# Will this change to a Trainium2 kernel pass its check?

The kernel runs 3 model parts in a row (glmedge, zamba, falcon3) on the 8 cores of one Trainium2 chip. It is written with Tile and Bass and kept as a source tree under src/, which a build step joins into one file. The check builds it, runs it in the instruction-level simulator with the race detector on, and compares the outputs with a reference. The source before the change passes.

## The change

~~~diff
--- a/src/glmedge/finish.py
+++ b/src/glmedge/finish.py
@@ -8,7 +8,7 @@
         g.all_x2 = k.arena.tile(X2, [P, TILES, OWN], BF16, "x2")
     x2 = g.x2[i] = g.all_x2[:, i, :]
     k.nc.vector.tensor_tensor(x2, total, g.x1[i][:], ALU.add)
-    yield (1500, 1500, 3500)[i]
+    yield (1500, 5000, 2500)[i]
     send_turned(k, i, x2, k.vectors.own("g_a_zamba"))
     if i == TILES - 1:
         yield k.exchange.left(("b", i)) + 3000
--- a/src/zamba/chain.py
+++ b/src/zamba/chain.py
@@ -1,13 +1,15 @@
 from src.zamba.conv import convolve_states, convolve_values
-from src.zamba.decay import fades, step_sizes
+from src.zamba.decay import begin_steps, fades, step_sizes
 from src.zamba.link import links
 from src.zamba.mix import mix, values_by_token
 from src.zamba.out import turn_gated
 def decays_and_links(k, z, i):
     while i and i - 1 not in z.gated:
         yield 300
+    begin_steps(k, z, i)
+    yield 2500
     steps = step_sizes(k, z, i)
-    yield 4500
+    yield 2500
     fades(k, z, i, steps)
     yield 1000
     convolve_states(k, z, i)
--- a/src/zamba/decay.py
+++ b/src/zamba/decay.py
@@ -1,20 +1,21 @@
 from src.common.types import ACT, ALU, BF16, F32, P
 from src.zamba.config import HEADS
 from src.zamba.plan import DECAYS, FADE, STEPS
-def step_sizes(k, z, i):
+def begin_steps(k, z, i):
     nc = k.nc
-    x, e, dt = z.small(0, "dt_x"), z.small(1, "dt_e"), z.small(2 + i % 2, "dt")
+    x, e = z.x[i], z.e[i] = z.small(0, "dt_x"), z.small(1, "dt_e")
     nc.vector.scalar_tensor_tensor(x[:], z.steps[i], z.factor[i][:], z.bias, ALU.mult, ALU.add)
     nc.scalar.activation(e[:], x[:], ACT.Abs)
     k.tables.exp(e[:], e[:], scale=-1.0)
     k.tables.log(e[:], e[:], bias=1.0)
-    nc.vector.scalar_tensor_tensor(dt[:], x[:], 0.0, e[:], ALU.max, ALU.add)
-    log = z.small(4, "log_decay", BF16)
+def step_sizes(k, z, i):
+    nc = k.nc
+    dt, log = z.dt[i], z.log[i] = z.small(2 + i % 2, "dt"), z.small(4, "log_decay", BF16)
+    nc.vector.scalar_tensor_tensor(dt[:], z.x[i][:], 0.0, z.e[i][:], ALU.max, ALU.add)
     nc.vector.tensor_tensor(log[:], dt[:], z.rate, ALU.mult)
     steps = k.arena.tile(STEPS, [P, HEADS, P], BF16, "steps", i)
     later = k.consts.upto[:].unsqueeze(1).to_broadcast([P, HEADS, P])
     nc.vector.tensor_tensor(steps[:], later, log[:].unsqueeze(2).to_broadcast([P, HEADS, P]), ALU.mult)
-    z.dt[i], z.log[i] = dt, log
     return steps
 def fades(k, z, i, steps):
     nc, c = k.nc, k.consts
--- a/src/zamba/finish.py
+++ b/src/zamba/finish.py
@@ -6,9 +6,10 @@
 def finish(k, z, i, x2):
     nc = k.nc
     yield k.exchange.left(("a", i)) + (0, 3000, 0)[i] + 1500
+    factor = z.end_factor(i)
+    rstd_of_parts(k, factor[:], sums(k.exchange.a[i][:]), ALL_CHANNELS, EPS)
+    yield 1500
     total = add_parts(k, k.exchange.a[i][:])
-    factor = z.stat(3)
-    rstd_of_parts(k, factor[:], sums(k.exchange.a[i][:]), ALL_CHANNELS, EPS)
     if i == 0:
         z.all_x3 = k.arena.tile(X3, [P, TILES, OWN], BF16, "x3")
     x3 = z.x3[i] = z.all_x3[:, i, :]
--- a/src/zamba/inproj.py
+++ b/src/zamba/inproj.py
@@ -7,6 +7,7 @@
     nc = k.nc
     factor = z.factor[i] = z.stat(i)
     rstd_of_parts(k, factor[:], sums(k.exchange.b[i][:]), WIDTH, EPS)
+    yield 2500
     diagonal = k.arena.tile(DIAGONAL, [P, 2, P], BF16, "diagonal", i)
     nc.vector.tensor_scalar_mul(diagonal[:, 0, :], k.consts.ident[:], factor[:])
     nc.vector.scalar_tensor_tensor(diagonal[:, 1, :], k.consts.ident[:], factor[:], diagonal[:, 0, :], ALU.mult, ALU.subtract)
--- a/src/zamba/plan.py
+++ b/src/zamba/plan.py
@@ -4,7 +4,7 @@
 from src.common.types import ALU, BF16, F32, KT, P, TILES, TOKENS, WIDTH
 from src.zamba.config import ALL_CHANNELS, CHANNELS, GROUPS, HEADS, NAME, STATE, TAPS
 WZ, WVAL, WBC, WDT, WO = Place("zin", 0), Place("zin", 16384), Place("zin", 32768), Place("zin", 36864), Place("qkv", 0)
-SKIP = Place("const", 3936)
+SKIP, FACTORS = Place("const", 3936), Place("const", 4064, 32, TILES)
 U, INTER, TAPS_D, SKIP_D = (Place("temp_b", at) for at in (0, 3872, 14592, 19712))
 VAL_T, GATED = Place("temp_b", 4896), Place("temp_b", 4896)
 PUT, GET = Place("temp_b", 5920, 256, TILES), Place("temp_b", 6688)
@@ -17,12 +17,14 @@
     def __init__(self, k):
         self.k, self.w = k, k.of(NAME)
         self.put, self.get, self.decayed, self.factor, self.silu_z, self.dt, self.log = {}, {}, {}, {}, {}, {}, {}
-        self.fade, self.decays, self.cross, self.row, self.steps, self.u_bank, self.val_t, self.gated, self.mix_t = {}, {}, {}, {}, {}, {}, {}, {}, {}
+        self.fade, self.decays, self.cross, self.row, self.x, self.e, self.steps, self.u_bank, self.val_t, self.gated, self.mix_t = ({} for _ in range(11))
         self.x3 = {}
     def small(self, n, name, dtype=F32):
         return self.k.arena.tile(SMALL, [P, HEADS], dtype, name, n)
     def stat(self, n):
         return self.k.arena.tile(STATS, [P, 1], F32, "zstat", n)
+    def end_factor(self, i):
+        return self.k.arena.tile(FACTORS, [P, 1], F32, "end_factor", i)
     def parts(self, rank):
         group = rank // 2 * STATE
         starts = (rank * CHANNELS, ALL_CHANNELS + group, ALL_CHANNELS + GROUPS * STATE + group)
~~~

## Review

The diff adds FACTORS at "const" 4064 with step 32, and moves dt_x and dt_e across a yield while they sit in SMALL. Where do SMALL, STATS, SKIP and the other "const" and small places of src/zamba/plan.py lie, and with what strides?

~~~text
$ cat -n src/zamba/plan.py | sed -n '1,75p'
1	from concourse import bass
2	from src.common.arena import Place
3	from src.common.stream import Weight
4	from src.common.types import ALU, BF16, F32, KT, P, TILES, TOKENS, WIDTH
5	from src.zamba.config import ALL_CHANNELS, CHANNELS, GROUPS, HEADS, NAME, STATE, TAPS
6	WZ, WVAL, WBC, WDT, WO = Place("zin", 0), Place("zin", 16384), Place("zin", 32768), Place("zin", 36864), Place("qkv", 0)
7	SKIP = Place("const", 3936)
8	U, INTER, TAPS_D, SKIP_D = (Place("temp_b", at) for at in (0, 3872, 14592, 19712))
9	VAL_T, GATED = Place("temp_b", 4896), Place("temp_b", 4896)
10	PUT, GET = Place("temp_b", 5920, 256, TILES), Place("temp_b", 6688)
11	VAL_DT, MIX_T, DECAYED = Place("temp_b", 6944), Place("temp_b", 6944), Place("temp_b", 7968, 1024, 2)
12	STEPS, FADE, CROSS = Place("temp_b", 10016), Place("temp_b", 10016), Place("temp_b", 12064)
13	FACTOR_ROW, DIAGONAL, DECAYS = Place("temp_b", 12832, 512, 2), Place("temp_b", 13856), Place("temp_b", 14368)
14	SILU_Z, SMALL, STATS = Place("temp_b", 20736, 1024, 2), Place("temp_b", 22784, 32, 5), Place("temp_b", 14464, 32, 4)
15	TILES_U = CHANNELS // P + 1
16	class Zamba:
17	    def __init__(self, k):
18	        self.k, self.w = k, k.of(NAME)
19	        self.put, self.get, self.decayed, self.factor, self.silu_z, self.dt, self.log = {}, {}, {}, {}, {}, {}, {}
20	        self.fade, self.decays, self.cross, self.row, self.steps, self.u_bank, self.val_t, self.gated, self.mix_t = {}, {}, {}, {}, {}, {}, {}, {}, {}
21	        self.x3 = {}
22	    def small(self, n, name, dtype=F32):
23	        return self.k.arena.tile(SMALL, [P, HEADS], dtype, name, n)
24	    def stat(self, n):
25	        return self.k.arena.tile(STATS, [P, 1], F32, "zstat", n)
26	    def parts(self, rank):
27	        group = rank // 2 * STATE
28	        starts = (rank * CHANNELS, ALL_CHANNELS + group, ALL_CHANNELS + GROUPS * STATE + group)
29	        return [bass.ds(start, width) for start, width in zip(starts, (CHANNELS, STATE, STATE))]
30	    def load_vectors(self):
31	        w, v = self.w, self.k.vectors
32	        v.pair("g_a_zamba", w["g_a"])
33	        v.column("g_o", w["g_o"].rearrange("(n c) -> n c", c=P))
34	        def rows(view):
35	            values, put, get = (w["taps"][:, columns] for columns in self.parts(self.k.early_rank))
36	            for m in range(TILES_U - 1):
37	                yield view[TAPS * m : TAPS * m + TAPS, :], values[:, m * P : m * P + P]
38	            yield view[TAPS * m + TAPS :, :STATE], put
39	            yield view[TAPS * m + TAPS :, STATE:], get
40	        v.columns("taps", TAPS * TILES_U, rows)
41	        for name in ("dt_bias", "a_log", "skip"):
42	            v.spread(name, w[name][:])
43	    def make_constants(self):
44	        k, nc, v = self.k, self.k.nc, self.k.vectors
45	        self.bias, self.rate = v.on_all("dt_bias"), v.on_all("a_log")
46	        k.tables.exp(self.rate, self.rate)
47	        nc.vector.tensor_scalar_mul(self.rate, self.rate, -1.0)
48	        skip = k.arena.tile(SKIP, [P, CHANNELS // P], F32, "skip")
49	        for half in range(2):
50	            rows = slice(half * STATE, half * STATE + STATE)
51	            nc.vector.tensor_copy(skip[rows, :], v.on_all("skip")[rows, half::2])
52	        self.skip_d = self._diagonals(SKIP_D, skip[:], "skip_d")
53	        self.taps_d = self._diagonals(TAPS_D, v["taps"], "taps_d")
54	    def start(self):
55	        self.u = self.k.arena.tile(U, [P, TILES_U, TAPS - 1 + TOKENS], BF16, "u")
56	        self.k.nc.vector.memset(self.u[:, :, : TAPS - 1], 0.0)
57	    def _diagonals(self, place, columns, name):
58	        n = columns.shape[1]
59	        out = self.k.arena.tile(place, [P, n, P], BF16, name)
60	        ident = self.k.consts.ident[:].unsqueeze(1).to_broadcast([P, n, P])
61	        self.k.nc.gpsimd.tensor_tensor(out[:], ident, columns.unsqueeze(2).to_broadcast([P, n, P]), ALU.mult)
62	        return out
63	    def load_weights(self):
64	        k, w, add = self.k, self.w, self.k.stream.add
65	        self.wz, self.wval = (Weight(k, at, name, WIDTH, CHANNELS, 2, "pair") for at, name in ((WZ, "wz"), (WVAL, "wval")))
66	        self.wdt = k.arena.tile(WDT, [P, KT, HEADS], BF16, "wdt")
67	        self.wbc = k.arena.tile(WBC, [P, KT, 2 * STATE], BF16, "wbc")
68	        values, put, get = (w["w_u"][:, columns] for columns in self.parts(k.rank))
69	        rows, tiles = "(r p j) c -> p r j c", "p (r j) c -> p r j c"
70	        both = ((put, slice(0, STATE)), (get, slice(STATE, 2 * STATE)))
71	        by_j = lambda t, order, j: t.rearrange(order, j=2, **({"p": P} if order == rows else {}))[:, :, j]
72	        add("states", self.wdt, *((by_j(self.wdt[:], tiles, j), by_j(w["w_dt"], rows, j)) for j in range(2)))
73	        add("states", self.wbc, *((by_j(self.wbc[:, :, at], tiles, j), by_j(source, rows, j)) for source, at in both for j in range(2)))
74	        for tile, (dst, src) in self.wval.loads(values):
75	            add("values", tile, *((dst[:, :, j], src[:, :, j]) for j in range(2)))
~~~

SMALL starts at 22784 of "temp_b" with step 32, five slots shared by every token tile; SKIP is at "const" 3936 and its tile is CHANNELS // P F32 wide. Following FACTORS = Place("const", 4064, 32, TILES) from the diff: which other places lie in "const", how large is that region, and what are TILES, CHANNELS and P?

~~~text
$ grep -rnE '"const"|const=|^TILES|^TOKENS|TILES, |CHANNELS.* = |^HEADS|HEADS.* = |^P\b.* = |class Place|def (pad|tile|claim|free)' src
src/main.py:16:def tile_stack_glmedge_zamba_falcon3_kernel(tc, ins, outs):
src/common/arena.py:13:    "const": 4288,
src/common/arena.py:20:class Place(NamedTuple):
src/common/arena.py:41:    def tile(self, place, shape, dtype, name, i=0):
src/common/stream.py:57:    def tiles_of(self, first, last):
src/common/consts.py:4:AT = {name: Place("const", 256 * i) for i, name in enumerate(("ident", "upto", "after", "ones", "hide"))}
src/common/consts.py:5:EPSILONS = Place("const", 256 * len(AT))
src/common/vectors.py:4:RAW, TURNED, ROW, SPREAD = Place("const", 1344), Place("const", 1600), Place("const", 1728), Place("const", 2304)
src/common/vectors.py:5:PAIRS_RAW, PAIRS = Place("const", 4160), Place("const", 4192)
src/common/exchange.py:2:from src.common.types import BF16, CORES, F32, OWN, P, TILES, U16
src/common/exchange.py:20:        self.staged = [nc.dram_tensor(f"staged_{i}", [P, CORES, tiles, OWN], BF16) for i, tiles in enumerate((TILES, TILES - 1))]
src/common/types.py:6:P = 128
src/common/types.py:7:TOKENS = 384
src/common/types.py:8:TILES = 3
src/zamba/config.py:3:HEADS, HEAD, STATE = 8, 64, 64
src/zamba/config.py:4:CHANNELS = HEADS * HEAD
src/zamba/config.py:5:ALL_CHANNELS, GROUPS = 4096, 4
src/zamba/plan.py:4:from src.common.types import ALU, BF16, F32, KT, P, TILES, TOKENS, WIDTH
src/zamba/plan.py:7:SKIP = Place("const", 3936)
src/zamba/plan.py:15:TILES_U = CHANNELS // P + 1
src/zamba/finish.py:13:        z.all_x3 = k.arena.tile(X3, [P, TILES, OWN], BF16, "x3")
src/glmedge/config.py:3:HEADS, HEAD = 2, 128
src/glmedge/mlp.py:6:from src.common.types import ACT, ALU, BF16, CORES, KT, OWN, P, TILES, WIDTH
src/glmedge/plan.py:4:from src.common.types import BF16, F32, KT, OWN, P, TILES, WIDTH
src/glmedge/plan.py:9:COS, SIN, GAIN, GAIN_RAW = (Place("const", at) for at in (3456, 3648, 3840, 3904))
src/glmedge/plan.py:10:STATS, FACTORS = Place("temp_b", 14080, 32, 16), Place("const", 4064, 32, TILES)
src/glmedge/plan.py:21:        self.x_own = tile(X_OWN, [P, TILES, OWN], BF16, "x_own")
src/glmedge/plan.py:26:        self.cos, self.sin = tile(COS, [P, TILES, 32], BF16, "cos"), tile(SIN, [P, TILES, 32], BF16, "sin")
src/glmedge/finish.py:8:        g.all_x2 = k.arena.tile(X2, [P, TILES, OWN], BF16, "x2")
src/glmedge/finish.py:15:        k.root.collect(0, TILES, g.all_x2[:])
src/falcon3/config.py:3:BATCH, HEADS, HEAD, CACHE = 16, 2, 256, 256
src/falcon3/plan.py:7:SEL, SEL_X, BY_ROW = Place("const", 3968), Place("const", 4000), Place("const", 4224)
src/falcon3/plan.py:19:    def tile(self, place, shape, dtype, name):
~~~

src/glmedge/plan.py line 10 places FACTORS at the same "const" 4064 with step 32, so end_factor shares bytes with a glmedge tile; src/falcon3/plan.py line 7 puts SEL_X at 4000, and CHANNELS and P make skip 4 columns. How does src/common/arena.py line 41 order or refuse a tile that lies over a live one?

~~~text
$ cat -n src/common/arena.py | sed -n '1,75p'
1	from typing import NamedTuple
2	from concourse.bass import MemoryType
3	from src.common.types import BF16, F32, P
4	REGIONS = {
5	    "gate_up": 49152,
6	    "down": 24576,
7	    "qkv": 16384,
8	    "wo": 8192,
9	    "zin": 37120,
10	    "ring_a": 3 * 4128,
11	    "ring_b": 3 * 4128,
12	    "small_x": 1024,
13	    "const": 4288,
14	    "resid": 6784,
15	    "partial": 2 * 4128,
16	    "temp_a": 9216,
17	    "temp_b": 23072,
18	}
19	BANK = 2048
20	class Place(NamedTuple):
21	    region: str
22	    offset: int
23	    size: int = 0
24	    copies: int = 1
25	    def at(self, i):
26	        return START[self.region] + self.offset + (i % self.copies) * self.size
27	def starts():
28	    at, out = 0, {}
29	    for name, size in REGIONS.items():
30	        assert size % 32 == 0, name
31	        out[name] = at
32	        at += size
33	    return out
34	START = starts()
35	class Arena:
36	    MAIN, SIDE, SINGLE = (0, 2), (4,), (6, 7)
37	    def __init__(self, tc, stack):
38	        self.sbuf = stack.enter_context(tc.sbuf_pool(name="arena", bufs=1))
39	        self.psum = stack.enter_context(tc.psum_pool(name="banks", bufs=1))
40	        self.turn = {self.MAIN: 0, self.SIDE: 0, self.SINGLE: 0}
41	    def tile(self, place, shape, dtype, name, i=0):
42	        width = 4 if dtype == F32 else 2
43	        for n in shape[1:]:
44	            width *= n
45	        end = place.offset + (place.size * place.copies if place.size else width)
46	        assert end <= REGIONS[place.region] and (not place.size or width <= place.size), (name, end, width)
47	        return self.sbuf.tile(list(shape), dtype, name=f"{name}_{i}", offset=place.at(i))
48	    def _banks(self, name, slots, size, dtype):
49	        self.turn[slots] += 1
50	        at = slots[(self.turn[slots] - 1) % len(slots)] * BANK
51	        return self.psum.tile([P, size // (4 if dtype == F32 else 2)], dtype, name=name, offset=at)
52	    def pair(self, name):
53	        self.turn[self.MAIN] += 1
54	        at = self.MAIN[(self.turn[self.MAIN] - 1) % len(self.MAIN)]
55	        return [self.psum.tile([P, 512], F32, name=f"{name}_{n}", offset=(at + n) * BANK) for n in range(2)]
56	    def main(self, n, name):
57	        return self.psum.tile([P, 512], F32, name=name, offset=n * BANK)
58	    def wide(self, name):
59	        return self._banks(name, self.SIDE, 2 * BANK, F32)
60	    def single(self, name, dtype=F32):
61	        return self._banks(name, self.SINGLE, BANK, dtype)
~~~

Arena.tile checks the region size and, for a place with a size, that the tile fits in it, and passes a fixed offset to sbuf.tile, so sharing is left to Tile's pool. Hazards named: end_factor over glmedge FACTORS and SEL_X; dt_x, dt_e and dt crossing yields; reordered engine streams and PSUM banks. From the diff's chain.py hunk, which generator order and which gates does src/zamba/chain.py set around begin_steps?

~~~text
$ cat -n src/zamba/chain.py | sed -n '1,60p'
1	from src.zamba.conv import convolve_states, convolve_values
2	from src.zamba.decay import fades, step_sizes
3	from src.zamba.link import links
4	from src.zamba.mix import mix, values_by_token
5	from src.zamba.out import turn_gated
6	def decays_and_links(k, z, i):
7	    while i and i - 1 not in z.gated:
8	        yield 300
9	    steps = step_sizes(k, z, i)
10	    yield 4500
11	    fades(k, z, i, steps)
12	    yield 1000
13	    convolve_states(k, z, i)
14	    yield 2500
15	    links(k, z, i)
16	def values_and_mix(k, z, i):
17	    yield 1200
18	    convolve_values(k, z, i)
19	    yield 1500
20	    with_dt = values_by_token(k, z, i)
21	    yield 1200
22	    while i not in z.silu_z:
23	        yield 300
24	    mix(k, z, i, with_dt)
25	    yield 2000
26	    turn_gated(k, z, i)
~~~

chain.py lines 7-15 let the decays branch wait only for i - 1 in z.gated, while lines 17-24 of values_and_mix wait only for silu_z; the diff delays dt by 2500 and links by 500. From those names: where are both generators, inproj and finish started, and where are dt, log, gated, silu_z, cross and factor written and read in src/?

~~~text
$ grep -rnE 'decays_and_links|values_and_mix|inproj|project_|z\.(dt|log|gated|silu_z|cross|factor|steps|row|decays|fade)\b|z\.(stat|small)\(|FACTORS|end_factor|g\.factor|\.x2\[|SEL_X|schedule' src
src/main.py:2:from src import schedule
src/main.py:18:        schedule.run(Kernel(tc, ins, outs, stack))
src/schedule.py:7:from src.zamba import chain, finish as zamba_finish, inproj, out
src/schedule.py:60:            loom.until(lambda: i + 1 in g.factor_m, *sides)
src/schedule.py:65:            loom.until(lambda: 0 in z.row, *sides)
src/schedule.py:67:            loom.weave(inproj.project_steps_and_states(k, z, 0), turned, *sides)
src/schedule.py:68:            loom.weave(inproj.project_values(k, z, 0, (0, 1)), turned, *sides)
src/schedule.py:86:    yield from inproj.factors(k, z, i)
src/schedule.py:95:        yield from zamba_finish.finish(k, z, 0, g.x2[0])
src/schedule.py:104:            loom.until(lambda: i in z.row, *rest)
src/schedule.py:105:            loom.weave(inproj.project_steps_and_states(k, z, i), before, *rest)
src/schedule.py:106:        first = Side(chain.decays_and_links(k, z, i))
src/schedule.py:108:            loom.weave(inproj.project_values(k, z, i, (0, 1)), before, first, *rest)
src/schedule.py:111:            loom.weave(out.project_out(k, z, i - 1), first, *rest)
src/schedule.py:112:            ends.append(Side(first_output() if i == 1 else zamba_finish.finish(k, z, i - 1, g.x2[i - 1])))
src/schedule.py:114:        loom.weave(inproj.project_values(k, z, i, (2, 3)), first, *rest)
src/schedule.py:115:        before = Side(chain.values_and_mix(k, z, i))
src/schedule.py:117:        loom.weave(inproj.project_gate(k, z, i), first, before, *rest)
src/schedule.py:120:    loom.weave(out.project_out(k, z, 2), *ends)
src/schedule.py:122:    ends.append(Side(zamba_finish.finish(k, z, 2, g.x2[2])))
src/schedule.py:126:    with k.tc.manual_schedule(engines=ENGINES):
src/zamba/mix.py:12:    scaled(k, with_dt[:], bank[:, :CHANNELS], z.dt[i][:])
src/zamba/mix.py:22:        nc.tensor.matmul(own[:, at], z.fade[i][:, h, :], with_dt[:, at], start=False, stop=h == HEADS - 1, skip_group_check=True)
src/zamba/mix.py:23:    gated = z.gated[i] = k.arena.tile(GATED, [P, CHANNELS], BF16, "gated", i)
src/zamba/mix.py:26:            nc.tensor.matmul(before, z.cross[i][:, j, :], z.decayed[j][:], start=j == 0, stop=j == i - 1)
src/zamba/mix.py:28:        scaled(k, inter[:], before, z.decays[i][:, 1, :])
src/zamba/mix.py:30:        nc.vector.tensor_tensor(gated[:], inter[:], z.silu_z[i][:], ALU.mult)
src/zamba/mix.py:32:        nc.vector.tensor_tensor(gated[:], own, z.silu_z[i][:], ALU.mult)
src/zamba/mix.py:35:            scaled(k, z.decayed[j][:], z.decayed[j][:], z.decays[i][:, 2, :], on=nc.gpsimd)
src/zamba/mix.py:37:        scaled(k, z.decayed[i][:], with_dt[:], z.decays[i][:, 0, :], on=nc.gpsimd)
src/zamba/link.py:9:    cross = z.cross[i] = k.arena.tile(CROSS, [P, 3, P], BF16, "cross", i)
src/zamba/link.py:13:    nc.vector.tensor_tensor(z.fade[i][:], z.fade[i][:], cross[:, i, :].unsqueeze(1).to_broadcast([P, HEADS, P]), ALU.mult)
src/zamba/chain.py:6:def decays_and_links(k, z, i):
src/zamba/chain.py:7:    while i and i - 1 not in z.gated:
src/zamba/chain.py:16:def values_and_mix(k, z, i):
src/zamba/chain.py:22:    while i not in z.silu_z:
src/zamba/inproj.py:8:    factor = z.factor[i] = z.stat(i)
src/zamba/inproj.py:17:    z.row[i] = k.arena.tile(FACTOR_ROW, [P, P], F32, "factor_row", i)
src/zamba/inproj.py:18:    nc.scalar.copy(z.row[i][:], bank[:, :P])
src/zamba/inproj.py:24:def project_steps_and_states(k, z, i):
(72 lines in all)
~~~

src/schedule.py lines 60-122 start the work through loom.until, loom.weave and Side, and z.gated is set at mix.py line 23. From that list: does the schedule hold values_and_mix(i) until links(i) is emitted, what can run finish(0) early, and which branch polls z.row before project_steps_and_states?

~~~text
$ cat -n src/schedule.py | sed -n '46,125p'
46	    first, second = Side(mlp.factor(k, g, 0)), Side(mlp.factor(k, g, 1))
47	    loom.until(lambda: first.done, first, last)
48	    k.stream.need("gate and up")
49	    loom.stream.wait = 0
50	    loom.weave(mlp.gate_up(k, g, 0, (0, 1)), second, last)
51	    k.read_rank()
52	    z.load_weights()
53	    loom.until(lambda: last.done and second.done, second, last)
54	    z.make_constants()
55	    f.make_constants()
56	    sides, keys_0 = [], Side(keys.turn_keys(k, f, 0), 8000)
57	    for i in range(3):
58	        turned = Side(mlp.turn_hidden(k, g, i), 3000)
59	        if i < 2:
60	            loom.until(lambda: i + 1 in g.factor_m, *sides)
61	            loom.weave(mlp.gate_up(k, g, i + 1, (0,)), turned, keys_0, *sides)
62	        else:
63	            drain(keys_0)
64	            z.start()
65	            loom.until(lambda: 0 in z.row, *sides)
66	            k.stream.need("values")
67	            loom.weave(inproj.project_steps_and_states(k, z, 0), turned, *sides)
68	            loom.weave(inproj.project_values(k, z, 0, (0, 1)), turned, *sides)
69	        loom.until(lambda: turned.done, turned, *sides)
70	        k.stream.need("down")
71	        k.stream.rate = 190.0
72	        loom.weave(mlp.down(k, g, i), *sides)
73	        sides.append(Side(finished(k, g, z, i)))
74	        if i == 0:
75	            factor = Side(mlp.factor(k, g, 2))
76	            sides.append(factor)
77	        if i < 2:
78	            loom.weave(mlp.gate_up(k, g, i + 1, (1,)), keys_0, *sides)
79	    return sides
80	def finished(k, g, z, i):
81	    end = glmedge_finish.finish(k, g, i)
82	    while i not in g.x2:
83	        yield next(end)
84	    after = next(end, 0)
85	    yield k.exchange.left(("b", i)) + (4000, 9000, 5000)[i]
86	    yield from inproj.factors(k, z, i)
87	    if after:
88	        yield 1000
89	        yield from end
90	def zamba_part(k, g, z, f, sides):
91	    loom = k.loom
92	    turned = Side(keys.turn_keys(k, f, 1))
93	    ends, before = [turned], None
94	    def first_output():
95	        yield from zamba_finish.finish(k, z, 0, g.x2[0])
96	        yield 3000
97	        while not turned.done:
98	            yield 500
99	        falcon3_rope.spread_zero(k, f)
100	        yield from falcon3_chain.decode(k, f, z.x3[0])
101	    for i in range(3):
102	        rest = sides + ends
103	        if i:
104	            loom.until(lambda: i in z.row, *rest)
105	            loom.weave(inproj.project_steps_and_states(k, z, i), before, *rest)
106	        first = Side(chain.decays_and_links(k, z, i))
107	        if i:
108	            loom.weave(inproj.project_values(k, z, i, (0, 1)), before, first, *rest)
109	            loom.until(lambda: before.done, before, first, *rest)
110	            k.stream.need("out")
111	            loom.weave(out.project_out(k, z, i - 1), first, *rest)
112	            ends.append(Side(first_output() if i == 1 else zamba_finish.finish(k, z, i - 1, g.x2[i - 1])))
113	            rest = sides + ends
114	        loom.weave(inproj.project_values(k, z, i, (2, 3)), first, *rest)
115	        before = Side(chain.values_and_mix(k, z, i))
116	        k.stream.need("gate")
117	        loom.weave(inproj.project_gate(k, z, i), first, before, *rest)
118	        loom.until(lambda: first.done, first, before, *rest)
119	    loom.until(lambda: before.done, before, *ends)
120	    loom.weave(out.project_out(k, z, 2), *ends)
121	    k.root.store()
122	    ends.append(Side(zamba_finish.finish(k, z, 2, g.x2[2])))
123	    loom.until(lambda: all(side.done for side in sides + ends), *sides, *ends)
124	def run(k):
125	    g, z, f = Glmedge(k), Zamba(k), Falcon3(k)
~~~

Schedule lines 106-118 hold no gate between links(i) and mix(i): first runs as a Side through lines 108-117, and line 118 waits on first only afterwards; row is polled at lines 65 and 104. From the names Side, weave, until and stream.wait there: how is the emission clock kept, and how much time does a step of project_values or project_gate add?

~~~text
$ grep -rnE 'class (Loom|Side)|def (weave|until|drain|run|step|advance|left|tick|need|add|project_|turn_gated|mix|links|factors)|yield (1|2|3|4|5|6|7|8|9|k|nc|from|len|cost|\(|max)|\.clock|\.rate\b|\.wait\b' src
src/schedule.py:40:        yield k.exchange.left(("a", 2)) + 5000
src/schedule.py:41:        yield from wo.attention_out(k, g, 2, side=True)
src/schedule.py:42:        yield from wo.second_norm(k, g, 2)
src/schedule.py:49:    loom.stream.wait = 0
src/schedule.py:71:        k.stream.rate = 190.0
src/schedule.py:85:    yield k.exchange.left(("b", i)) + (4000, 9000, 5000)[i]
src/schedule.py:86:    yield from inproj.factors(k, z, i)
src/schedule.py:88:        yield 1000
src/schedule.py:89:        yield from end
src/schedule.py:95:        yield from zamba_finish.finish(k, z, 0, g.x2[0])
src/schedule.py:96:        yield 3000
src/schedule.py:98:            yield 500
src/schedule.py:100:        yield from falcon3_chain.decode(k, f, z.x3[0])
src/schedule.py:124:def run(k):
src/common/stream.py:10:        self.k, self.turn, self.queue, self.rate = k, 0, deque(), RATE
src/common/stream.py:20:    def add(self, label, tile, *pieces, run=RUN):
src/common/stream.py:30:            yield self._next() / self.rate if self.queue else 500
src/common/stream.py:34:    def need(self, label):
src/common/stream.py:51:    def add(self, label, source):
src/common/stream.py:61:        yield from loads
src/common/weave.py:2:class Side:
src/common/weave.py:4:        self.steps, self.wait, self.done = steps, wait, False
src/common/weave.py:6:        self.wait -= ns
src/common/weave.py:7:        while not self.done and self.wait <= 0:
src/common/weave.py:9:            self.done, self.wait = wait is None, wait or 0
src/common/weave.py:10:    def drain(self):
src/common/weave.py:14:def drain(*sides):
src/common/weave.py:17:class Loom:
src/common/weave.py:19:        self.clock, self.stream = 0, None
src/common/weave.py:21:        self.clock += ns
src/common/weave.py:24:    def weave(self, main, *sides):
src/common/weave.py:29:    def until(self, ready, *sides):
src/common/weave.py:33:        self.until(lambda: self.clock >= time, *sides)
src/common/exchange.py:27:    def left(self, key):
src/common/exchange.py:28:        return max(0, self.due[key] - self.loom.clock)
src/common/exchange.py:30:        self.due[key] = self.loom.clock + LATENCY
src/common/residual.py:9:def add_parts(k, parts, on_pe=True):
src/build.py:175:    def needs(a, b, seen):  # whether loading a needs b loaded first
src/zamba/mix.py:14:def mix(k, z, i, with_dt):
src/zamba/link.py:4:def links(k, z, i):
(96 lines in all)
~~~

src/common/weave.py lines 6-33 decrement each Side's wait by the ns of the main generator's step, and schedule.py line 114 runs project_values(i, (2, 3)) before values_and_mix starts. From those calls: which ns does src/zamba/inproj.py yield per step, where is silu_z set in it, and where does it read factor, diagonal and row?

~~~text
$ cat -n src/zamba/inproj.py | sed -n '1,75p'
1	from src.common.exchange import sums
2	from src.common.norms import rstd_of_parts
3	from src.common.types import ALU, BF16, F32, KT, P, WIDTH
4	from src.zamba.config import CHANNELS, EPS, HEADS, TAPS
5	from src.zamba.plan import DIAGONAL, FACTOR_ROW, SILU_Z, TILES_U
6	def factors(k, z, i):
7	    nc = k.nc
8	    factor = z.factor[i] = z.stat(i)
9	    rstd_of_parts(k, factor[:], sums(k.exchange.b[i][:]), WIDTH, EPS)
10	    diagonal = k.arena.tile(DIAGONAL, [P, 2, P], BF16, "diagonal", i)
11	    nc.vector.tensor_scalar_mul(diagonal[:, 0, :], k.consts.ident[:], factor[:])
12	    nc.vector.scalar_tensor_tensor(diagonal[:, 1, :], k.consts.ident[:], factor[:], diagonal[:, 0, :], ALU.mult, ALU.subtract)
13	    yield 1500
14	    bank = k.arena.single("factor_row")
15	    for part in range(2):
16	        nc.tensor.matmul(bank[:, :P], k.consts.ones[:], diagonal[:, part, :], start=part == 0, stop=part == 1)
17	    z.row[i] = k.arena.tile(FACTOR_ROW, [P, P], F32, "factor_row", i)
18	    nc.scalar.copy(z.row[i][:], bank[:, :P])
19	def to_tokens(k, z, i, row, tiles):
20	    count = tiles.stop - tiles.start
21	    raw = z.u_bank[i][tiles.start // (TILES_U - 1)][:, : count * P].rearrange("p (m f) -> p m f", m=count)
22	    out = z.u[:, tiles, TAPS - 1 + i * P : TAPS - 1 + i * P + P]
23	    k.nc.vector.tensor_tensor(out, raw, row[:].unsqueeze(1).to_broadcast([P, count, P]), ALU.mult)
24	def project_steps_and_states(k, z, i):
25	    nc = k.nc
26	    z.u_bank[i] = [k.arena.main(n, f"u{n}") for n in range(2)]
27	    bank = z.u_bank[i][1]
28	    z.steps[i] = bank[:, P : P + HEADS]
29	    for n in range(KT):
30	        k.stream.mark = nc.tensor.matmul(z.steps[i], k.exchange.operand(i, n), z.wdt[:, n, :], start=n == 0, stop=n == KT - 1).ins.name
31	        yield 50
32	    for n in range(KT):
33	        k.stream.mark = nc.tensor.matmul(bank[:, :P], z.wbc[:, n, :], k.exchange.operand(i, n), start=n == 0, stop=n == KT - 1).ins.name
34	        yield P
35	    to_tokens(k, z, i, z.row[i], slice(TILES_U - 1, TILES_U))
36	def project_values(k, z, i, tiles):
37	    bank = z.u_bank[i][0]
38	    for m in tiles:
39	        for n in range(KT):
40	            w = z.wval[n, m * P : m * P + P]
41	            to = bank[:, m * P : m * P + P]
42	            k.stream.mark = k.nc.tensor.matmul(to, w, k.exchange.operand(i, n), start=n == 0, stop=n == KT - 1).ins.name
43	            yield P
44	    if m == TILES_U - 2:
45	        to_tokens(k, z, i, z.row[i], slice(0, TILES_U - 1))
46	def project_gate(k, z, i):
47	    bank = k.arena.main(2, "z")
48	    for n in range(KT):
49	        to = bank[:, :CHANNELS]
50	        k.stream.mark = k.nc.tensor.matmul(to, k.exchange.operand(i, n), z.wz[n], start=n == 0, stop=n == KT - 1).ins.name
51	        yield CHANNELS
52	    z.silu_z[i] = k.arena.tile(SILU_Z, [P, CHANNELS], BF16, "silu_z", i)
53	    k.tables.silu(z.silu_z[i][:], bank[:, :CHANNELS], scale=z.factor[i][:])
~~~

inproj.py yields P per value matmul and CHANNELS per gate matmul, and sets silu_z after the last gate matmul at line 52; row is read by to_tokens at line 35 and 45. Following SMALL, STATS and FACTORS: which tiles lie in "temp_b" elsewhere, who reads factor_m, and who uses zamba's small slots, PSUM banks, fade and cross?

~~~text
$ grep -rnE 'temp_b"|factor_m|tile\(FACTORS|tile\(SEL_X|\(SEL_X|z\.small\(|^KT|arena\.(single|wide|main|pair)\(|^LATENCY' src
src/schedule.py:60:            loom.until(lambda: i + 1 in g.factor_m, *sides)
src/common/arena.py:17:    "temp_b": 23072,
src/common/vectors.py:37:        bank = k.arena.single("vectors_t", BF16)[:].rearrange("p (n f) -> p n f", n=8)
src/common/vectors.py:41:        bank = k.arena.single("spread")
src/common/exchange.py:8:LATENCY = 7000
src/common/types.py:12:KT = WIDTH // P
src/common/residual.py:11:        bank = k.arena.single("parts")
src/common/residual.py:24:    bank = k.arena.single("turned", BF16)[:].rearrange("p (n f) -> p n f", n=8)
src/zamba/mix.py:9:    bank = k.arena.single("val", BF16)
src/zamba/mix.py:16:    both = k.arena.wide("mix")
src/zamba/link.py:6:    bank = k.arena.single("cross")[:].rearrange("p (j f) -> p j f", j=4)
src/zamba/inproj.py:14:    bank = k.arena.single("factor_row")
src/zamba/inproj.py:26:    z.u_bank[i] = [k.arena.main(n, f"u{n}") for n in range(2)]
src/zamba/inproj.py:47:    bank = k.arena.main(2, "z")
src/zamba/decay.py:6:    x, e, dt = z.small(0, "dt_x"), z.small(1, "dt_e"), z.small(2 + i % 2, "dt")
src/zamba/decay.py:12:    log = z.small(4, "log_decay", BF16)
src/zamba/decay.py:21:    bank = k.arena.wide("exponents")
src/zamba/decay.py:25:    sums = k.arena.single("sums")
src/zamba/plan.py:8:U, INTER, TAPS_D, SKIP_D = (Place("temp_b", at) for at in (0, 3872, 14592, 19712))
src/zamba/plan.py:9:VAL_T, GATED = Place("temp_b", 4896), Place("temp_b", 4896)
src/zamba/plan.py:10:PUT, GET = Place("temp_b", 5920, 256, TILES), Place("temp_b", 6688)
src/zamba/plan.py:11:VAL_DT, MIX_T, DECAYED = Place("temp_b", 6944), Place("temp_b", 6944), Place("temp_b", 7968, 1024, 2)
src/zamba/plan.py:12:STEPS, FADE, CROSS = Place("temp_b", 10016), Place("temp_b", 10016), Place("temp_b", 12064)
src/zamba/plan.py:13:FACTOR_ROW, DIAGONAL, DECAYS = Place("temp_b", 12832, 512, 2), Place("temp_b", 13856), Place("temp_b", 14368)
src/zamba/plan.py:14:SILU_Z, SMALL, STATS = Place("temp_b", 20736, 1024, 2), Place("temp_b", 22784, 32, 5), Place("temp_b", 14464, 32, 4)
src/zamba/conv.py:5:    bank = k.arena.single("conv")
src/zamba/out.py:10:    bank = k.arena.single("mix_t", BF16)[:].rearrange("p (n f) -> p n f", n=8)
src/zamba/out.py:20:        bank, copy = k.arena.main(2 + c % 2, "zout"), (nc.vector.tensor_copy if c % 2 else nc.scalar.copy)
src/glmedge/prologue.py:12:        bank = k.arena.single("x_t", BF16)[:].rearrange("p (n f) -> p n f", n=8)
src/glmedge/mlp.py:13:    g.factor_m[i] = g.stat(i, place=FACTORS)
src/glmedge/mlp.py:14:    rstd_of_parts(k, g.factor_m[i][:], sums(k.exchange.b[i][:]), WIDTH, EPS)
src/glmedge/mlp.py:16:    nc, pipe, factor = k.nc, k.pipe, g.factor_m[i]
src/glmedge/mlp.py:17:    banks = {half: [k.arena.main(2 * half + n, "gate_up") for n in range(2)] for half in halves}
src/glmedge/mlp.py:44:        bank = k.arena.single("hid_t", BF16)[:].rearrange("p (n f) -> p n f", n=8)
src/glmedge/mlp.py:53:        bank = k.arena.main(2 + c % 2 if c < 2 or i == TILES - 1 else c % 2, "down")
src/glmedge/rope.py:24:    bank = k.arena.single("qk_t", BF16)[:].rearrange("p (n f) -> p n f", n=8)
src/glmedge/plan.py:10:STATS, FACTORS = Place("temp_b", 14080, 32, 16), Place("const", 4064, 32, TILES)
src/glmedge/plan.py:11:QK, TURNED_QK, BY_COS, BY_SIN = (Place("temp_b", at) for at in (0, 1536, 2304, 3072))
src/glmedge/plan.py:12:V, K_T, Q_T = Place("temp_b", 3840, 256, TILES), Place("temp_b", 4608), Place("temp_b", 5376, 512, 2)
src/glmedge/plan.py:13:PROBS, PROBS_T, MIXED = Place("temp_b", 6400, 1536, 2), Place("temp_b", 9472, 1536, 2), Place("temp_b", 12544, 512, TILES)
(59 lines in all)
~~~

mlp.py takes the glmedge FACTORS tile at line 13, fills it at line 14 and takes it up again at line 16 for gate_up, which schedule.py emits before zamba_part; SEL_X width was not shown. LATENCY is 7000 in src/common/exchange.py. The diff moves sends of ("b", i) and reads the sums of exchange.a before add_parts: which waits, semaphores, counts and buffers order those there?

~~~text
$ cat -n src/common/exchange.py | sed -n '1,80p'
1	from src.common.arena import Place
2	from src.common.types import BF16, CORES, F32, OWN, P, TILES, U16
3	ROW = OWN + 2
4	RING_A, RING_B = Place("ring_a", 0, 4128, 3), Place("ring_b", 0, 4128, 3)
5	SMALL = Place("small_x", 0)
6	GROUP = [list(range(CORES))]
7	LANES = 24
8	LATENCY = 7000
9	def sums(view):
10	    return view[..., OWN:ROW].bitcast(F32)
11	def words(view):
12	    return view.bitcast(U16)
13	class Exchange:
14	    def __init__(self, tc, arena, stack, loom):
15	        nc = tc.nc
16	        self.used, self.loom, self.due = 0, loom, {}
17	        self.a = [arena.tile(RING_A, [P, CORES, ROW], BF16, "ring_a", i) for i in range(TILES)]
18	        self.b = [arena.tile(RING_B, [P, CORES, ROW], BF16, "ring_b", i) for i in range(TILES)]
19	        self.small = arena.tile(SMALL, [P, CORES, 64], BF16, "small_x")
20	        self.staged = [nc.dram_tensor(f"staged_{i}", [P, CORES, tiles, OWN], BF16) for i, tiles in enumerate((TILES, TILES - 1))]
21	        self.staged_last = nc.dram_tensor("staged_last", [16, CORES, 2 * OWN], BF16)
22	        into = [t[:] for t in (*self.a, *self.b, self.small, *self.staged, self.staged_last)]
23	        self.cc = stack.enter_context(tc.collective(replica_groups=GROUP, shared_outs=into, sems=LANES))
24	    def lane(self):
25	        self.used += 1
26	        return self.cc.sems[self.used - 1]
27	    def left(self, key):
28	        return max(0, self.due[key] - self.loom.clock)
29	    def _send(self, key, dst, src, **how):
30	        self.due[key] = self.loom.clock + LATENCY
31	        lane = self.lane()
32	        inc = self.cc.remote_dma_broadcast_einops(words(dst), words(src), remote_sem=lane, **how)
33	        self.cc.wait_inc(lane, inc, acquire=[dst])
34	    def gather(self, key, dst, src):
35	        self._send(key, dst, src, repeat="R p f -> S p R f")
36	    def scatter(self, key, dst, src):
37	        self._send(key, dst, src, rearrange="R p S f -> S p R f")
38	    def operand(self, i, n):
39	        return self.b[i][:, n // 2, n % 2 * P : n % 2 * P + P]
~~~

Each _send takes a new lane and wait_inc acquires dst, so this core's later reads of dst wait for the arrivals, whichever comes first; src/common/exchange.py shows no count the change moves. schedule.py lines 106-118 leave links(i) before mix(i) to timing alone: how does src/common/weave.py turn the matmul columns into ns, and does it lose overshoot?

~~~text
$ cat -n src/common/weave.py | sed -n '1,36p'
1	COLUMNS_PER_NS = 1.5
2	class Side:
3	    def __init__(self, steps, wait=0):
4	        self.steps, self.wait, self.done = steps, wait, False
5	    def pass_time(self, ns):
6	        self.wait -= ns
7	        while not self.done and self.wait <= 0:
8	            wait = next(self.steps, None)
9	            self.done, self.wait = wait is None, wait or 0
10	    def drain(self):
11	        for _ in self.steps:
12	            pass
13	        self.done = True
14	def drain(*sides):
15	    for side in sides:
16	        side.drain()
17	class Loom:
18	    def __init__(self):
19	        self.clock, self.stream = 0, None
20	    def _pass_time(self, ns, sides):
21	        self.clock += ns
22	        for side in sides:
23	            side.pass_time(ns)
24	    def weave(self, main, *sides):
25	        for columns in main:
26	            ns = columns / COLUMNS_PER_NS
27	            self._pass_time(ns, sides)
28	            self.stream.pass_time(ns)
29	    def until(self, ready, *sides):
30	        while not ready():
31	            self._pass_time(250, sides)
32	    def reach(self, time, *sides):
33	        self.until(lambda: self.clock >= time, *sides)
~~~

It did: 1.5 columns per ns, overshoot lost, until ticks of 250. With 16 k-steps, i = 0 now emits links at the fourth 250 tick after project_gate and mix at the second; before, links came at the first. Which of fade, decays and cross does links write that mix(0) reads, what is WIDTH, and what width has SEL_X?

~~~text
$ grep -rnE 'z\.(decays|fade|cross|put|get)\b|cross|^WIDTH|def need|sel_x|SEL_X|with_dt\[|own\b.*=|in range\(HEADS\)' src
src/common/stream.py:34:    def need(self, label):
src/common/types.py:9:WIDTH = 2048
src/build.py:67:        self.own = bound(n for n in self.tree.body if n not in self.drop)
src/build.py:175:    def needs(a, b, seen):  # whether loading a needs b loaded first
src/zamba/mix.py:12:    scaled(k, with_dt[:], bank[:, :CHANNELS], z.dt[i][:])
src/zamba/mix.py:17:    own, before = both[:, :CHANNELS], both[:, 512:]
src/zamba/mix.py:19:        nc.tensor.matmul(own[:, m * P : m * P + P], z.val_t[i][:, m, :], z.skip_d[:, m, :], start=m == 0, stop=False, skip_group_check=True)
src/zamba/mix.py:20:    for h in range(HEADS):
src/zamba/mix.py:22:        nc.tensor.matmul(own[:, at], z.fade[i][:, h, :], with_dt[:, at], start=False, stop=h == HEADS - 1, skip_group_check=True)
src/zamba/mix.py:26:            nc.tensor.matmul(before, z.cross[i][:, j, :], z.decayed[j][:], start=j == 0, stop=j == i - 1)
src/zamba/mix.py:28:        scaled(k, inter[:], before, z.decays[i][:, 1, :])
src/zamba/mix.py:35:            scaled(k, z.decayed[j][:], z.decayed[j][:], z.decays[i][:, 2, :], on=nc.gpsimd)
src/zamba/mix.py:37:        scaled(k, z.decayed[i][:], with_dt[:], z.decays[i][:, 0, :], on=nc.gpsimd)
src/zamba/link.py:6:    bank = k.arena.single("cross")[:].rearrange("p (j f) -> p j f", j=4)
src/zamba/link.py:8:        nc.tensor.matmul(bank[:, j, :], z.put[j][:], z.get[i][:], start=True, stop=True)
src/zamba/link.py:9:    cross = z.cross[i] = k.arena.tile(CROSS, [P, 3, P], BF16, "cross", i)
src/zamba/link.py:10:    nc.vector.tensor_tensor(cross[:, i, :], bank[:, i, :], k.consts.upto[:], ALU.mult)
src/zamba/link.py:12:        nc.vector.tensor_copy(cross[:, :i, :], bank[:, :i, :])
src/zamba/link.py:13:    nc.vector.tensor_tensor(z.fade[i][:], z.fade[i][:], cross[:, i, :].unsqueeze(1).to_broadcast([P, HEADS, P]), ALU.mult)
src/zamba/decay.py:28:    fade = z.fade[i] = k.arena.tile(FADE, [P, HEADS, P], BF16, "fade", i)
src/zamba/decay.py:30:    decays = z.decays[i] = k.arena.tile(DECAYS, [P, 3, HEADS], F32, "decays", i)
src/zamba/plan.py:20:        self.fade, self.decays, self.cross, self.row, self.steps, self.u_bank, self.val_t, self.gated, self.mix_t = {}, {}, {}, {}, {}, {}, {}, {}, {}
src/zamba/conv.py:13:    z.put[i], z.get[i] = k.arena.tile(PUT, [STATE, P], BF16, "put", i), k.arena.tile(GET, [STATE, P], BF16, "get", i)
src/zamba/conv.py:14:    k.tables.silu(z.put[i][:], bank[:STATE, :P])
src/zamba/conv.py:15:    k.tables.silu(z.get[i][:], bank[STATE:, :P])
src/glmedge/mlp.py:55:        products = [(bank[:], hid_t[:, m, :], g.down[m, slice(512 * c, 512 * c + 512)], m == 0, m == BLOCKS - 1) for m in range(BLOCKS)]
src/glmedge/plan.py:21:        self.x_own = tile(X_OWN, [P, TILES, OWN], BF16, "x_own")
src/glmedge/plan.py:25:        self.down = Weight(k, DOWN, "down", HIDDEN, WIDTH, 1)
src/glmedge/plan.py:52:        own = self.w["x"][:, bass.ds(self.k.early_rank * OWN, OWN)].rearrange("(i p) c -> p i c", p=P)
src/glmedge/attention.py:11:    for h in range(HEADS):
src/glmedge/attention.py:26:    turn(nc, k.consts, bank, [probs[:, h, s * P : s * P + P] for s in range(i + 1) for h in range(HEADS)])
src/falcon3/rope.py:33:        for g in range(HEADS):
src/falcon3/plan.py:7:SEL, SEL_X, BY_ROW = Place("const", 3968), Place("const", 4000), Place("const", 4224)
src/falcon3/plan.py:32:        self.sel, self.sel_x = self.tile(SEL, [P, 4, 4], BF16, "sel"), self.tile(SEL_X, [P, 2, BATCH], BF16, "sel_x")
src/falcon3/plan.py:36:        self._ones(self.sel_x, [[-STEP * BATCH, 2], [-STEP, BATCH]], -FIRST)
src/falcon3/finish.py:9:        nc.tensor.matmul(out, f.sel_x[:, half, :], x3, start=True, stop=False)
src/falcon3/scores.py:24:    stats, own = f.tile(STATS, [P, 4], F32, "fstats"), f.tile(PROBS, [P, BATCH], F32, "own_new")
~~~

links sets z.cross[i] at link.py line 9, writes the tile from line 10 on and masks fade at line 13; mix(0) needs fade, decays and dt, which exist, so no lookup fails. WIDTH is 2048 and SEL_X ends at 4064, where FACTORS begins. Open: decay.py and conv.py bodies, Stream.need, rstd_of_parts and add_parts internals, and the rest of temp_b. Does the check report wrong values?

## Verdict

1. The change delays fades, convolve_states and links by 500 nominal ns in decays_and_links. Nothing gates mix(i) on links(i): mix polls silu_z alone (chain.py 22), and first.done is awaited afterwards (schedule.py 118).
2. weave.py: 128 columns give 85.33 ns, 512 give 341.33, and overshoot is lost. WIDTH 2048 gives 32 value steps and 16 gate steps at i = 0.
3. Before: fades at gate step 6, states at 9, links at the first 250 tick after the gate; mix later, its wait being 300.
4. Now: begin_steps at value step 1, step_sizes at 31, fades at gate step 8, states at 11. Five gate steps take 1706.67 of 2500, leaving 793.33: links at tick 4. values_and_mix polls at gate steps 14, 15, 16, then waits 300: mix at tick 2.
5. mix(0) multiplies by z.fade[0] (mix.py 22) before link.py 13 multiplies it by cross. No KeyError: cross is read for earlier tiles only. Tile likely orders the late write after the read, so no race.
6. Closed: FACTORS spans 4064 to 4160, between SEL_X (4000 + 64) and PAIRS_RAW; glmedge factor_m is read in gate_up, emitted before zamba_part. wait_inc acquires dst, so sums may come first.
7. Open, weighed low: other temp_b tiles over SMALL, norm internals, Stream.need, overflow in unmasked fade. Token tile 0 gets unmasked fade, hence wrong values.

Forecast: wrong values.

## The check

~~~text
tile_stack_glmedge_zamba_falcon3.py: 48 modules, 1567 lines
Relative error of output 0 in the simulator: 4.297e-03
Relative error of output 1 in the simulator: 2.605e-01
Relative error of output 2 in the simulator: 4.733e-01
E   AssertionError: relative error 2.604934e-01 > 2e-2 in output 1
E   assert 0.260493364586436 < 0.02
1 failed
~~~

## Finding the cause

The check did report wrong values: outputs 1 and 2 are off by 2.605e-01 and 4.733e-01, while output 0 stays at 4.297e-03. Mix(0) before links(0) would spoil zamba's token tile 0 and what falcon3 decodes from it. Which stage writes each of the outs?

~~~text
$ grep -rnE 'outs\b|k\.out\b|root\.(collect|store)|\.collect\(' src
src/main.py:16:def tile_stack_glmedge_zamba_falcon3_kernel(tc, ins, outs):
src/main.py:18:        schedule.run(Kernel(tc, ins, outs, stack))
src/schedule.py:121:    k.root.store()
src/common/root.py:30:        return self.k.outs[n][i * P : i * P + P, :].rearrange("p (r c) -> p r c", c=OWN)
src/common/exchange.py:23:        self.cc = stack.enter_context(tc.collective(replica_groups=GROUP, shared_outs=into, sems=LANES))
src/common/kernel.py:11:    def __init__(self, tc, ins, outs, stack):
src/common/kernel.py:12:        self.tc, self.nc, self.ins, self.outs = tc, tc.nc, ins, outs
src/zamba/finish.py:18:        k.root.collect(1, TILES - 1, z.all_x3[:, : TILES - 1])
src/zamba/finish.py:23:        k.root.store((k.root.rows(1, i), arrived[:, :, :OWN]))
src/glmedge/finish.py:15:        k.root.collect(0, TILES, g.all_x2[:])
src/falcon3/finish.py:18:    rows = lambda half: k.outs[2][half * BATCH : half * BATCH + BATCH, :].rearrange("b (r c) -> b r c", c=OWN)
src/falcon3/finish.py:19:    k.root.store(*((rows(half), staged[:, half]) for half in range(2)))
~~~

The order found puts mix(0) two 250 ns ticks ahead of links(0), with chain.py polling silu_z alone before mix. Following that poll in the diff's file: how do the changed lines of src/zamba/chain.py stand now, and is each line of the poll unique there for a patch?

~~~text
$ cat -n src/zamba/chain.py | sed -n '1,30p'
1	from src.zamba.conv import convolve_states, convolve_values
2	from src.zamba.decay import begin_steps, fades, step_sizes
3	from src.zamba.link import links
4	from src.zamba.mix import mix, values_by_token
5	from src.zamba.out import turn_gated
6	def decays_and_links(k, z, i):
7	    while i and i - 1 not in z.gated:
8	        yield 300
9	    begin_steps(k, z, i)
10	    yield 2500
11	    steps = step_sizes(k, z, i)
12	    yield 2500
13	    fades(k, z, i, steps)
14	    yield 1000
15	    convolve_states(k, z, i)
16	    yield 2500
17	    links(k, z, i)
18	def values_and_mix(k, z, i):
19	    yield 1200
20	    convolve_values(k, z, i)
21	    yield 1500
22	    with_dt = values_by_token(k, z, i)
23	    yield 1200
24	    while i not in z.silu_z:
25	        yield 300
26	    mix(k, z, i, with_dt)
27	    yield 2000
28	    turn_gated(k, z, i)
~~~

links line 13 masks fade by cross, and earlier output showed only parts of the file. From z.cross at link.py line 9: is it set in the same step as the masking at line 13, without a yield between, so that its presence could mark that links(i) has been emitted?

~~~text
$ cat -n src/zamba/link.py | sed -n '1,14p'
1	from src.common.types import ALU, BF16, P
2	from src.zamba.config import HEADS
3	from src.zamba.plan import CROSS
4	def links(k, z, i):
5	    nc = k.nc
6	    bank = k.arena.single("cross")[:].rearrange("p (j f) -> p j f", j=4)
7	    for j in range(i + 1):
8	        nc.tensor.matmul(bank[:, j, :], z.put[j][:], z.get[i][:], start=True, stop=True)
9	    cross = z.cross[i] = k.arena.tile(CROSS, [P, 3, P], BF16, "cross", i)
10	    nc.vector.tensor_tensor(cross[:, i, :], bank[:, i, :], k.consts.upto[:], ALU.mult)
11	    if i:
12	        nc.vector.tensor_copy(cross[:, :i, :], bank[:, :i, :])
13	    nc.vector.tensor_tensor(z.fade[i][:], z.fade[i][:], cross[:, i, :].unsqueeze(1).to_broadcast([P, HEADS, P]), ALU.mult)
~~~

outs 0, 1 and 2 come from glmedge, zamba and falcon3 (root.collect 0 and 1, falcon3/finish.py 18), which fits a fault starting in zamba. links sets z.cross[i] and masks fade in one call without a yield. Does making mix also poll z.cross bring outputs 1 and 2 under 2e-2?

The check names output 1 (2.605e-01) and then output 2 (4.733e-01); output 0, written from glmedge x2, is sound. In the changed chain.py the yields 2500 and 2500 at lines 10 and 12 replace one of 4500, so links at line 17 comes later, while values_and_mix polls z.silu_z alone at line 24. For i = 0 links falls on the fourth 250 ns tick after project_gate (793.33 left) and mix on the second (300 left). So mix(0) multiplies by z.fade[0] (mix.py 22) before link.py 13 has multiplied it by cross, which carries the put and get products and the upto mask. Token tile 0 of zamba is wrong, and falcon3 decodes from z.x3[0]. Before the change links came at the first tick.

~~~diff
--- a/src/zamba/chain.py
+++ b/src/zamba/chain.py
@@ -21,7 +21,7 @@
     yield 1500
     with_dt = values_by_token(k, z, i)
     yield 1200
-    while i not in z.silu_z:
+    while i not in z.silu_z or i not in z.cross:
         yield 300
     mix(k, z, i, with_dt)
     yield 2000
~~~

The check likely passes: mix(0) now follows links(0), both on the fourth tick, since first is stepped ahead of before, and outputs 1 and 2 should fall to a few 1e-3. Output 0 should stay at 4.297e-03. The yields of the change are all kept.

~~~text
tile_stack_glmedge_zamba_falcon3.py: 48 modules, 1567 lines
Relative error of output 0 in the simulator: 4.297e-03
Relative error of output 1 in the simulator: 6.472e-03
Relative error of output 2 in the simulator: 7.220e-03
1 passed
~~~

## Why

In src/zamba/chain.py the change puts two yields of 2500 where one of 4500 stood, so links(0) is emitted later, while values_and_mix polled z.silu_z alone before mix. By the counts from weave.py, mix(0) then falls on the second 250 ns tick after project_gate and links(0) on the fourth. So mix.py line 22 multiplies by z.fade[0] before link.py line 13 multiplies it by cross. Outputs 1 and 2 stood at 2.605e-01 and 4.733e-01; with only z.cross added to the poll, they fell to 6.472e-03 and 7.220e-03. The runs do not print the emission order itself. In these versions the result held where, by these counts, links(0) was emitted before mix(0), through the yields before the change and through the poll afterwards, and failed where mix(0) came first.

Read before the verdict: src/zamba/plan.py:1-75, src/common/arena.py:1-75, src/zamba/chain.py:1-60, src/schedule.py:46-125, src/zamba/inproj.py:1-75, src/common/exchange.py:1-80, src/common/weave.py:1-36.
